# Will this change to a Trainium2 kernel pass its check?

The kernel runs 3 model parts in a row (nomic, lumina, bloom560) on the 8 cores of one Trainium2 chip. It is written with Tile and Bass and kept as a source tree under src/, which a build step joins into one file. The check builds it, runs it in the instruction-level simulator with the race detector on, and compares the outputs with a reference. The source before the change passes.

## The change

~~~diff
--- a/src/bloom560/attend.py
+++ b/src/bloom560/attend.py
@@ -1,4 +1,4 @@
-from src.bloom560.config import CHUNKS, EPS, HEADS, PARTS, PAST, ROWS, SCALE, TOKENS
+from src.bloom560.config import CHUNKS, EPS, GROUPS, HEADS, PARTS, PAST, ROWS, SCALE, TOKENS
 from src.common import exchange, norm, project
 from src.common.kinds import ACT, ALU, AX, BF, F32, P
 def receive(nc, tc, arena, first):
@@ -15,47 +15,55 @@
     project.accumulate(nc, pv[:], ((h[:, c, :], ahead.wqkv[:, 2, c, :]) for c in range(CHUNKS)))
     for i in range(HEADS):
         rows = slice(64 * i, 64 * i + 64)
-        spots = ahead.qblk[rows, i : TOKENS * ROWS : ROWS + 2]
-        nc.vector.tensor_scalar(spots, ps[rows, 0, :], ahead.vecs["b_q"][rows], None, ALU.add)
+        spots = ahead.qblk[rows].rearrange("p (g n) -> p g n", g=GROUPS)[:, :, i :: ROWS + 2]
+        q = ps[rows, 0, :].rearrange("p (g i) -> p g i", g=GROUPS)
+        nc.vector.tensor_scalar(spots, q, ahead.vecs["b_q"][rows], None, ALU.add)
     new_k = arena.tile("b_newk", [P, TOKENS], BF)
     nc.vector.tensor_scalar(new_k[:], ps[:, 1, :], ahead.vecs["b_k"], None, ALU.add)
     new_v = arena.tile("b_newv", [TOKENS, P], BF)
     nc.vector.tensor_tensor(new_v[:], pv[:], ahead.bv[:], ALU.add)
-    return new_k, new_v
+    xb = arena.tile("b_xb", [P, CHUNKS, TOKENS], F32)
+    nc.vector.tensor_tensor(xb[:], x, ahead.vecs["b_o"].unsqueeze(2).to_broadcast([P, CHUNKS, TOKENS]), ALU.add)
+    return new_k, new_v, xb
+def _groups(nc, out, held, moving):
+    for i in range(TOKENS // GROUPS):
+        for g in range(GROUPS):
+            b = g * GROUPS + i
+            nc.tensor.matmul(out[ROWS * g : ROWS * (g + 1)], held(b), moving(b), start=i == 0, stop=i == TOKENS // GROUPS - 1)
 def attend(nc, tc, arena, consts, ahead, new_k, new_v):
-    past, new = arena.bank("bs", [ROWS, PAST]), arena.bank("bn", [ROWS, 1])
-    for b in range(TOKENS):
-        q = ahead.qblk[:, b * ROWS : (b + 1) * ROWS]
-        nc.tensor.matmul(past[:], q, ahead.kt[:, b, :], start=b == 0, stop=b == TOKENS - 1)
-    for b in range(TOKENS):
-        q = ahead.qblk[:, b * ROWS : (b + 1) * ROWS]
-        nc.tensor.matmul(new[:], q, new_k[:, b : b + 1], start=b == 0, stop=b == TOKENS - 1)
-    s = arena.tile("b_s", [ROWS, PAST + 1], F32)
+    past, new = arena.bank("bs", [P, PAST]), arena.bank("bn", [P, 1])
+    q = lambda b: ahead.qblk[:, b * ROWS : (b + 1) * ROWS]
+    _groups(nc, past, q, lambda b: ahead.kt[:, b, :])
+    _groups(nc, new, q, lambda b: new_k[:, b : b + 1])
+    s = arena.tile("b_s", [P, PAST + 1], F32)
     nc.vector.scalar_tensor_tensor(s[:, :PAST], past[:], SCALE, ahead.alibi[:], ALU.mult, ALU.add)
     nc.vector.tensor_scalar(s[:, PAST:], new[:], SCALE, None, ALU.mult)
-    stats = arena.tile("b_stats", [ROWS, 16], F32)
+    stats = arena.tile("b_stats", [P, 16], F32)
     neg, total, inv = stats[:, 0:1], stats[:, 1:2], stats[:, 2:3]
     nc.vector.reduce_max(neg, s[:], AX.X, negate=True)
-    p = arena.tile("b_p", [ROWS, PAST + 1], BF)
+    p = arena.tile("b_p", [P, PAST + 1], BF)
     nc.scalar.activation(p[:], s[:], ACT.Exp, bias=neg, accum_out=total)
+    pt = arena.bank("bt", [P, PARTS, P], BF)
+    for c in range(PARTS):
+        nc.tensor.transpose(pt[:, c, :], p[:, c * P : (c + 1) * P], consts.ident)
+    spots = ahead.pblk[:].rearrange("p c (g n) -> p c g n", g=GROUPS)
+    turned = pt[:].rearrange("p c (g r) -> p c g r", g=GROUPS)
+    for h in range(HEADS):
+        nc.vector.tensor_copy(spots[:, :, :, h :: ROWS + 2], turned[:, :, :, h : 2 * GROUPS : 2])
     nc.vector.reciprocal(inv, total)
-    pt = arena.bank("bt", [P, PARTS, ROWS], BF)
-    for c in range(PARTS):
-        nc.tensor.transpose(pt[:, c, :], p[:, c * P : (c + 1) * P], consts.ident[:ROWS, :ROWS])
-    for c in range(PARTS):
-        spots = ahead.pblk[:, c, :].rearrange("p (b r) -> p b r", r=ROWS)
-        for b in range(TOKENS):
-            nc.vector.tensor_copy(spots[:, b, 2 * b : 2 * b + 2], pt[:, c, 2 * b : 2 * b + 2])
-    pn = arena.tile("b_pn", [ROWS, 2, ROWS], BF)
+    pn = arena.tile("b_pn", [P, 2, P], BF)
     nc.vector.tensor_scalar(pn[:, 0, :TOKENS], ahead.seq, p[:, PAST:], None, ALU.mult)
-    pnt = arena.bank("bn", [TOKENS, ROWS], BF)
-    nc.tensor.transpose(pnt[:], pn[:, 0, :TOKENS], consts.ident[:ROWS, :ROWS])
+    pnt = arena.bank("bn", [TOKENS, P], BF)
+    nc.tensor.transpose(pnt[:], pn[:, 0, :TOKENS], consts.ident)
     nc.vector.tensor_copy(pn[:TOKENS, 1, :], pnt[:])
-    mix = arena.bank("bm", [ROWS, HEADS, 64])
-    pairs = [(pn[:TOKENS, 1, :], new_v[:].rearrange("b (h e) -> b h e", h=HEADS))]
-    pairs += [(ahead.pblk[:, c, b * ROWS : (b + 1) * ROWS], ahead.v[:, b, :, c, :]) for b in range(TOKENS) for c in range(PARTS)]
-    project.accumulate(nc, mix[:], pairs)
-    own = arena.tile("b_mixm", [ROWS, P], BF)
+    mix = arena.bank("bm", [P, HEADS, 64])
+    nc.tensor.matmul(mix[:], pn[:TOKENS, 1, :], new_v[:].rearrange("b (h e) -> b h e", h=HEADS), start=True, stop=False)
+    for n in range(PARTS * TOKENS):
+        g, c, i = n % GROUPS, n // GROUPS % PARTS, n // (GROUPS * PARTS)
+        b = g * GROUPS + i
+        nc.tensor.matmul(mix[ROWS * g : ROWS * (g + 1)], ahead.pblk[:, c, b * ROWS : (b + 1) * ROWS], ahead.v[:, b, :, c, :],
+                         start=False, stop=n >= PARTS * TOKENS - GROUPS)
+    own = arena.tile("b_mixm", [P, P], BF)
     nc.vector.scalar_tensor_tensor(own[:], mix[:].rearrange("r h e -> r (h e)"), inv, ahead.own, ALU.mult, ALU.mult)
     turned = arena.bank("bv", [P, TOKENS])
     nc.tensor.matmul(turned[:], own[:], ahead.seq, start=True, stop=True)
--- a/src/bloom560/config.py
+++ b/src/bloom560/config.py
@@ -1,6 +1,7 @@
 TOKENS, DIM, CHUNKS = 16, 1024, 8
 HEADS, PAST, PARTS = 2, 512, 4
 HID_TILES = 4
-ROWS = TOKENS * HEADS
+GROUPS = 4
+ROWS = 32
 SCALE, EPS = 0.125, 1e-5
 
--- a/src/bloom560/inputs.py
+++ b/src/bloom560/inputs.py
@@ -1,12 +1,14 @@
 import numpy as np
 from src.bloom560.cache import positions
-from src.bloom560.config import CHUNKS, DIM, HEADS, HID_TILES, PARTS, PAST, ROWS, TOKENS
+from src.bloom560.config import CHUNKS, DIM, GROUPS, HEADS, HID_TILES, PARTS, PAST, ROWS, TOKENS
+from src.bloom560.plan import SELECT
 from src.common import vectors
 from src.common.kinds import ALU, BF, F32, P
 def _select():
-    r = np.arange(ROWS)
+    r = np.arange(P)
+    used = r % ROWS < 2 * GROUPS
     own = (r[:, None] % 2 == np.arange(P)[None, :] // 64).astype(np.float32)
-    seq = (r[:, None] // 2 == np.arange(TOKENS)[None, :]).astype(np.float32)
+    seq = (used[:, None] & (r[:, None] // ROWS * 4 + r[:, None] % ROWS // 2 == np.arange(TOKENS)[None, :])).astype(np.float32)
     head = (r[:, None] == r[None, :] % 2).astype(np.float32)
     return np.concatenate([own, seq, head], axis=1)
 class Ahead:
@@ -27,19 +29,19 @@
         nc.gpsimd.memset(self.pblk[:], 0.0)
     def _selections(self, nc, arena, slope):
         table = nc.inline_tensor(_select(), name="b_select")
-        wide = arena.tile("b_sel_f", [ROWS, 176], F32)
+        wide = arena.tile("b_sel_f", [P, SELECT], F32)
         nc.gpsimd.dma_start(out=wide[:], in_=table[:, :])
-        low = arena.tile("b_sel", [ROWS, 176], BF)
+        low = arena.tile("b_sel", [P, SELECT], BF)
         nc.vector.tensor_copy(low[:], wide[:])
         self.own, self.seq = wide[:, 0:P], low[:, P : P + TOKENS]
         two = arena.tile("b_slope", [HEADS, 16], BF)
         nc.gpsimd.dma_start(out=two[:, 0:1], in_=slope.rearrange("(h a) -> h a", a=1))
-        ps = arena.bank("vec", [ROWS, 1])
-        nc.tensor.matmul(ps[:], low[0:HEADS, 144:176], two[:, 0:1], start=True, stop=True)
+        ps = arena.bank("vec", [P, 1])
+        nc.tensor.matmul(ps[:], low[0:HEADS, P + TOKENS :], two[:, 0:1], start=True, stop=True)
         order = np.arange(PAST).reshape(P, PARTS).T.reshape(PAST)
         dist = nc.inline_tensor((order - PAST).astype(np.float32), name="b_dist")
-        self.alibi = arena.tile("b_alibi", [ROWS, PAST], F32)
-        nc.gpsimd.dma_start(out=self.alibi[:], in_=dist.rearrange("(a n) -> a n", a=1).squeeze(0).partition_broadcast(ROWS))
+        self.alibi = arena.tile("b_alibi", [P, PAST], F32)
+        nc.gpsimd.dma_start(out=self.alibi[:], in_=dist.rearrange("(a n) -> a n", a=1).squeeze(0).partition_broadcast(P))
         nc.vector.tensor_scalar(self.alibi[:], self.alibi[:], ps[:], None, ALU.mult)
     def _values(self, arena, stream, v):
         self.v = arena.tile("b_v", [P, TOKENS, HEADS, PARTS, 64], BF)
--- a/src/bloom560/mlp.py
+++ b/src/bloom560/mlp.py
@@ -1,26 +1,29 @@
 from src.bloom560.config import CHUNKS, DIM, EPS, HID_TILES, TOKENS
 from src.common import exchange, norm, project
 from src.common.kinds import ACT, ALU, AX, BF, F32, P
-def mix_out(nc, arena, consts, x, mix, ahead):
+def _wide(cols, chunks):
+    return cols.unsqueeze(2).to_broadcast([P, chunks, TOKENS])
+def mix_out(nc, arena, consts, xb, mix, ahead):
     ps = arena.bank("bq", [P, CHUNKS, TOKENS])
     x2 = arena.tile("b_x2", [P, CHUNKS, TOKENS], F32)
     for d in range(CHUNKS):
         cols = slice(d * P, (d + 1) * P)
         project.accumulate(nc, ps[:, d, :], ((ahead.wo[:, r, cols], mix[:, r, :]) for r in range(CHUNKS)))
-    for d in range(CHUNKS):
-        bias = ahead.vecs["b_o"][:, d : d + 1]
-        nc.vector.scalar_tensor_tensor(x2[:, d, :], ps[:, d, :], bias, x[:, d, :], ALU.add, ALU.add)
+    nc.vector.tensor_tensor(x2[:], ps[:], xb[:], ALU.add)
     h = arena.tile("b_h", [P, CHUNKS, TOKENS], BF)
     norm.layer_norm(nc, arena, consts, "b_ln2", x2[:], CHUNKS, TOKENS, EPS, ahead.vecs["g_m"], ahead.vecs["b_m"], h[:])
-    return x2, h
-def mlp(nc, tc, arena, consts, x2, h, ahead, out):
+    x2b = arena.tile("b_x2b", [P, CHUNKS, TOKENS], F32)
+    nc.vector.tensor_tensor(x2b[:], x2[:], _wide(ahead.vecs["b_down"], CHUNKS), ALU.add)
+    return x2b, h
+def mlp(nc, tc, arena, consts, x2b, h, ahead, out):
     ps = arena.bank("bs", [P, HID_TILES, TOKENS])
     hid = arena.tile("b_hid", [P, HID_TILES, TOKENS], BF)
     for j in range(HID_TILES):
         cols = slice(j * P, (j + 1) * P)
         project.accumulate(nc, ps[:, j, :], ((ahead.up[:, c, cols], h[:, c, :]) for c in range(CHUNKS)))
-    for j in range(HID_TILES):
-        nc.scalar.activation(hid[:, j, :], ps[:, j, :], ACT.Gelu_apprx_tanh, bias=ahead.vecs["b_up"][:, j : j + 1])
+    pre = arena.tile("b_pre", [P, HID_TILES, TOKENS], F32)
+    nc.vector.tensor_tensor(pre[:], ps[:], _wide(ahead.vecs["b_up"], HID_TILES), ALU.add)
+    nc.scalar.activation(hid[:], pre[:], ACT.Gelu_apprx_tanh)
     ps = arena.bank("bq", [P, CHUNKS, TOKENS])
     for d in range(CHUNKS):
         cols = slice(d * P, (d + 1) * P)
@@ -32,9 +35,7 @@
     total = arena.tile("b_sum", [P, CHUNKS, TOKENS], F32)
     nc.vector.tensor_reduce(total[:], parts[:].rearrange("p r c n -> p c n r"), AX.X, ALU.add)
     y = arena.tile("b_y", [P, CHUNKS, TOKENS], BF)
-    for d in range(CHUNKS):
-        bias = ahead.vecs["b_down"][:, d : d + 1]
-        nc.vector.scalar_tensor_tensor(y[:, d, :], total[:, d, :], bias, x2[:, d, :], ALU.add, ALU.add)
+    nc.vector.tensor_tensor(y[:], total[:], x2b[:], ALU.add)
     nat = arena.bank("bt", [TOKENS, CHUNKS, P], BF)
     for d in range(CHUNKS):
         nc.tensor.transpose(nat[:, d, :], y[:, d, :], consts.ident)
--- a/src/bloom560/plan.py
+++ b/src/bloom560/plan.py
@@ -2,12 +2,13 @@
 from src.common.arena import Buf
 from src.common.norm import norm_bufs
 T2, T4 = TOKENS * 2, TOKENS * 4
+SELECT = 128 + TOKENS + 128
 BUFS = [
     Buf("b_vec_rows", 256, "l.ffn", "b.in"),
     Buf("b_vec", 54 * 4, "l.ffn", "b.ffn"),
     Buf("b_bv", 256, "l.ffn", "b.att"),
-    Buf("b_sel_f", 176 * 4, "l.ffn", "b.att"),
-    Buf("b_sel", 176 * 2, "l.ffn", "b.att"),
+    Buf("b_sel_f", SELECT * 4, "l.ffn", "b.att"),
+    Buf("b_sel", SELECT * 2, "l.ffn", "b.att"),
     Buf("b_slope", 64, "l.ffn", "b.att"),
     Buf("b_alibi", PAST * 4, "l.ffn", "b.att"),
     Buf("b_v", TOKENS * 2 * PARTS * 64 * 2, "l.ffn", "b.att"),
@@ -25,11 +26,14 @@
     Buf("b_s", (PAST + 1) * 4, "b.att", "b.att"),
     Buf("b_p", (PAST + 1) * 2, "b.att", "b.att"),
     Buf("b_stats", 64, "b.att", "b.att"),
-    Buf("b_pn", 2 * ROWS * 2, "b.att", "b.att"),
+    Buf("b_pn", 2 * 128 * 2, "b.att", "b.att"),
     Buf("b_mixm", 256, "b.att", "b.att"),
     Buf("b_mixt", T2, "b.att", "b.mix"),
     Buf("b_mixall", 8 * T2, "b.att", "b.mix"),
     Buf("b_x2", CHUNKS * T4, "b.mix", "b.ffn"),
+    Buf("b_xb", CHUNKS * T4, "b.in", "b.mix"),
+    Buf("b_x2b", CHUNKS * T4, "b.mix", "b.ffn"),
+    Buf("b_pre", HID_TILES * T4, "b.ffn", "b.ffn"),
     Buf("b_hid", HID_TILES * T2, "b.ffn", "b.ffn"),
     Buf("b_part", CHUNKS * T4, "b.ffn", "b.ffn"),
     Buf("b_parts", 8 * CHUNKS * T4, "b.ffn", "b.ffn"),
--- a/src/schedule.py
+++ b/src/schedule.py
@@ -119,13 +119,13 @@
             ahead = b_inputs.Ahead(nc, arena, stream, consts, ins, cache)
         with scope("b_in"):
             x = b_attend.receive(nc, tc, arena, first)
-            new = b_attend.project_heads(nc, arena, consts, x, ahead)
+            *new, xb = b_attend.project_heads(nc, arena, consts, x, ahead)
         with scope("l_out"):
             l_out.run(outs[1], consts.pid, x)
         with scope("b_att"):
             mix = b_attend.attend(nc, tc, arena, consts, ahead, *new)
         with scope("b_mix"):
-            x2, h = b_mlp.mix_out(nc, arena, consts, x, mix, ahead)
+            x2, h = b_mlp.mix_out(nc, arena, consts, xb, mix, ahead)
         with scope("b_ffn"):
             b_mlp.mlp(nc, tc, arena, consts, x2, h, ahead, outs[2])
 
~~~

## Review

The diff repacks attention scores from 32 rows to 128 partitions in four groups, through the tiles qblk and pblk and the banks bs, bn, bt, bm. Which lines in src name the banks, the tiles and ROWS, and where are their sizes and lifetimes declared?

~~~text
$ grep -rnE 'qblk|pblk|ROWS|"(bs|bn|bt|bm|bq|bv|vec)"|def bank|b_sel|b_xb|b_x2' src
src/bloom560/config.py:4:ROWS = TOKENS * HEADS
src/bloom560/inputs.py:3:from src.bloom560.config import CHUNKS, DIM, HEADS, HID_TILES, PARTS, PAST, ROWS, TOKENS
src/bloom560/inputs.py:7:    r = np.arange(ROWS)
src/bloom560/inputs.py:24:        self.qblk = arena.tile("b_qblk", [P, TOKENS * ROWS], BF)
src/bloom560/inputs.py:25:        self.pblk = arena.tile("b_pblk", [P, PARTS, TOKENS * ROWS], BF)
src/bloom560/inputs.py:26:        nc.gpsimd.memset(self.qblk[:], 0.0)
src/bloom560/inputs.py:27:        nc.gpsimd.memset(self.pblk[:], 0.0)
src/bloom560/inputs.py:29:        table = nc.inline_tensor(_select(), name="b_select")
src/bloom560/inputs.py:30:        wide = arena.tile("b_sel_f", [ROWS, 176], F32)
src/bloom560/inputs.py:32:        low = arena.tile("b_sel", [ROWS, 176], BF)
src/bloom560/inputs.py:37:        ps = arena.bank("vec", [ROWS, 1])
src/bloom560/inputs.py:41:        self.alibi = arena.tile("b_alibi", [ROWS, PAST], F32)
src/bloom560/inputs.py:42:        nc.gpsimd.dma_start(out=self.alibi[:], in_=dist.rearrange("(a n) -> a n", a=1).squeeze(0).partition_broadcast(ROWS))
src/bloom560/mlp.py:5:    ps = arena.bank("bq", [P, CHUNKS, TOKENS])
src/bloom560/mlp.py:6:    x2 = arena.tile("b_x2", [P, CHUNKS, TOKENS], F32)
src/bloom560/mlp.py:17:    ps = arena.bank("bs", [P, HID_TILES, TOKENS])
src/bloom560/mlp.py:24:    ps = arena.bank("bq", [P, CHUNKS, TOKENS])
src/bloom560/mlp.py:38:    nat = arena.bank("bt", [TOKENS, CHUNKS, P], BF)
src/bloom560/plan.py:1:from src.bloom560.config import CHUNKS, DIM, HID_TILES, PARTS, PAST, ROWS, TOKENS
src/bloom560/plan.py:9:    Buf("b_sel_f", 176 * 4, "l.ffn", "b.att"),
src/bloom560/plan.py:10:    Buf("b_sel", 176 * 2, "l.ffn", "b.att"),
src/bloom560/plan.py:19:    Buf("b_qblk", TOKENS * ROWS * 2, "l.ffn", "b.att"),
src/bloom560/plan.py:20:    Buf("b_pblk", PARTS * TOKENS * ROWS * 2, "l.ffn", "b.att"),
src/bloom560/plan.py:28:    Buf("b_pn", 2 * ROWS * 2, "b.att", "b.att"),
src/bloom560/plan.py:32:    Buf("b_x2", CHUNKS * T4, "b.mix", "b.ffn"),
src/bloom560/attend.py:1:from src.bloom560.config import CHUNKS, EPS, HEADS, PARTS, PAST, ROWS, SCALE, TOKENS
src/bloom560/attend.py:11:    ps = arena.bank("bq", [P, 2, TOKENS])
src/bloom560/attend.py:14:    pv = arena.bank("bv", [TOKENS, P])
src/bloom560/attend.py:18:        spots = ahead.qblk[rows, i : TOKENS * ROWS : ROWS + 2]
src/bloom560/attend.py:26:    past, new = arena.bank("bs", [ROWS, PAST]), arena.bank("bn", [ROWS, 1])
src/bloom560/attend.py:28:        q = ahead.qblk[:, b * ROWS : (b + 1) * ROWS]
src/bloom560/attend.py:31:        q = ahead.qblk[:, b * ROWS : (b + 1) * ROWS]
src/bloom560/attend.py:33:    s = arena.tile("b_s", [ROWS, PAST + 1], F32)
src/bloom560/attend.py:36:    stats = arena.tile("b_stats", [ROWS, 16], F32)
src/bloom560/attend.py:39:    p = arena.tile("b_p", [ROWS, PAST + 1], BF)
src/bloom560/attend.py:42:    pt = arena.bank("bt", [P, PARTS, ROWS], BF)
src/bloom560/attend.py:44:        nc.tensor.transpose(pt[:, c, :], p[:, c * P : (c + 1) * P], consts.ident[:ROWS, :ROWS])
src/bloom560/attend.py:46:        spots = ahead.pblk[:, c, :].rearrange("p (b r) -> p b r", r=ROWS)
src/bloom560/attend.py:49:    pn = arena.tile("b_pn", [ROWS, 2, ROWS], BF)
src/bloom560/attend.py:51:    pnt = arena.bank("bn", [TOKENS, ROWS], BF)
(55 lines in all)
~~~

The listing, cut at 40 of 55 lines, showed plan.py declaring byte sizes and stage spans for b_sel_f, b_sel, b_qblk, b_pblk and b_pn. Which live intervals surround the entries the diff adds, namely b_xb, b_x2b and b_pre, and what else is live in the stages from l.ffn to b.ffn?

~~~text
$ cat -n src/bloom560/plan.py | sed -n '1,50p'
1	from src.bloom560.config import CHUNKS, DIM, HID_TILES, PARTS, PAST, ROWS, TOKENS
2	from src.common.arena import Buf
3	from src.common.norm import norm_bufs
4	T2, T4 = TOKENS * 2, TOKENS * 4
5	BUFS = [
6	    Buf("b_vec_rows", 256, "l.ffn", "b.in"),
7	    Buf("b_vec", 54 * 4, "l.ffn", "b.ffn"),
8	    Buf("b_bv", 256, "l.ffn", "b.att"),
9	    Buf("b_sel_f", 176 * 4, "l.ffn", "b.att"),
10	    Buf("b_sel", 176 * 2, "l.ffn", "b.att"),
11	    Buf("b_slope", 64, "l.ffn", "b.att"),
12	    Buf("b_alibi", PAST * 4, "l.ffn", "b.att"),
13	    Buf("b_v", TOKENS * 2 * PARTS * 64 * 2, "l.ffn", "b.att"),
14	    Buf("b_kt", TOKENS * PAST * 2, "l.att", "b.att"),
15	    Buf("b_wqkv", 3 * CHUNKS * 128 * 2, "l.ffn", "b.att"),
16	    Buf("b_wo", CHUNKS * DIM * 2, "l.out", "b.ffn"),
17	    Buf("b_up", CHUNKS * HID_TILES * 256, "l.out", "b.ffn"),
18	    Buf("b_down", HID_TILES * DIM * 2, "l.out", "b.ffn"),
19	    Buf("b_qblk", TOKENS * ROWS * 2, "l.ffn", "b.att"),
20	    Buf("b_pblk", PARTS * TOKENS * ROWS * 2, "l.ffn", "b.att"),
21	    Buf("b_x", 8 * CHUNKS * T2, "b.in", "b.ffn"),
22	    Buf("b_h", CHUNKS * T2, "b.in", "b.ffn"),
23	    Buf("b_newk", T2, "b.in", "b.att"),
24	    Buf("b_newv", 256, "b.in", "b.att"),
25	    Buf("b_s", (PAST + 1) * 4, "b.att", "b.att"),
26	    Buf("b_p", (PAST + 1) * 2, "b.att", "b.att"),
27	    Buf("b_stats", 64, "b.att", "b.att"),
28	    Buf("b_pn", 2 * ROWS * 2, "b.att", "b.att"),
29	    Buf("b_mixm", 256, "b.att", "b.att"),
30	    Buf("b_mixt", T2, "b.att", "b.mix"),
31	    Buf("b_mixall", 8 * T2, "b.att", "b.mix"),
32	    Buf("b_x2", CHUNKS * T4, "b.mix", "b.ffn"),
33	    Buf("b_hid", HID_TILES * T2, "b.ffn", "b.ffn"),
34	    Buf("b_part", CHUNKS * T4, "b.ffn", "b.ffn"),
35	    Buf("b_parts", 8 * CHUNKS * T4, "b.ffn", "b.ffn"),
36	    Buf("b_sum", CHUNKS * T4, "b.ffn", "b.ffn"),
37	    Buf("b_y", CHUNKS * T2, "b.ffn", "b.ffn"),
38	    Buf("b_out", DIM * 2, "b.ffn", "b.ffn"),
39	    *norm_bufs(Buf, "b_ln1", CHUNKS, TOKENS, "b.in", "b.in"),
40	    *norm_bufs(Buf, "b_ln2", CHUNKS, TOKENS, "b.mix", "b.mix"),
41	]
~~~

The same listing showed tiles and banks obtained through arena.tile and arena.bank in attend.py and inputs.py, and the diff adds entries of type Buf imported from src.common.arena. Where are the class, the placement and the bank map defined, and which code uses them?

~~~text
$ grep -rnE 'Arena|arena import|banks|class Buf|def (tile|bank|place|pack|close|open)|BUFS|STAGES|stages|scope\(' src
src/main.py:16:def tile_stack_nomic_lumina_bloom560_kernel(tc, ins, outs):
src/bloom560/plan.py:2:from src.common.arena import Buf
src/bloom560/plan.py:5:BUFS = [
src/schedule.py:2:from src.banks import BANKS, STAGES
src/schedule.py:11:from src.common.arena import Arena, Buf
src/schedule.py:41:        tc.tile_pool(name="banks", bufs=1, space=bass.MemoryType.PSUM) as psum,
src/schedule.py:43:        bufs = consts_mod.BUFS + n_plan.BUFS + l_plan.BUFS + b_plan.BUFS + PAGES
src/schedule.py:44:        arena = Arena(tc, sbuf, psum, bufs, BANKS, STAGES)
src/schedule.py:48:        with scope("n_in"):
src/schedule.py:60:        with scope("n_qkv"), tc.manual_schedule(engines={ENG.PE, ENG.Activation, ENG.DVE}):
src/schedule.py:63:        with scope("n_in"):
src/schedule.py:66:        with scope("n_att"):
src/schedule.py:68:        with scope("l_mod"):
src/schedule.py:71:        with scope("n_mix"):
src/schedule.py:79:        with scope("n_ffn"):
src/schedule.py:82:        with scope("l_ahead"):
src/schedule.py:88:        with scope("n_ln2"):
src/schedule.py:91:        with scope("l_in"):
src/schedule.py:94:        with scope("n_rest"), tc.issue_after(last.ins):
src/schedule.py:96:        with scope("l_qkv"):
src/schedule.py:102:        with scope("n_out"):
src/schedule.py:106:        with scope("l_att"):
src/schedule.py:108:        with scope("b_keys"):
src/schedule.py:110:        with scope("l_mix"):
src/schedule.py:113:        with scope("l_ffn"):
src/schedule.py:118:        with scope("b_ahead"):
src/schedule.py:120:        with scope("b_in"):
src/schedule.py:123:        with scope("l_out"):
src/schedule.py:125:        with scope("b_att"):
src/schedule.py:127:        with scope("b_mix"):
src/schedule.py:129:        with scope("b_ffn"):
src/banks.py:1:from src.common.arena import Banks
src/banks.py:2:STAGES = ["n.in", "n.qkv", "n.att", "n.mix", "n.ffn", "n.ln2", "l.in", "n.rest", "l.qkv", "l.att", "l.mix", "l.ffn",
src/common/norm.py:16:    def close(self, eps):
src/common/arena.py:3:class Buf(NamedTuple):
src/common/arena.py:18:def layout(bufs, stages, limit):
src/common/arena.py:19:    when = {s: i for i, s in enumerate(stages)}
src/common/arena.py:37:class Arena:
src/common/arena.py:38:    def __init__(self, tc, sbuf, psum, bufs, banks, stages):
src/common/arena.py:40:        self.at = layout(bufs, stages, tc.nc.sbuf_bytes_remaining - 1024)
(54 lines in all)
~~~

The grep placed Buf, layout and Arena in src/common/arena.py and BANKS in src/banks.py; plan.py gave stage spans b.in, b.att, b.mix, b.ffn. Hazards named: SBUF bytes, PSUM bank size and sharing, lost waits, partial PSUM groups. How does layout place buffers and refuse overflow?

~~~text
$ cat -n src/common/arena.py | sed -n '1,70p'
1	from typing import NamedTuple
2	from src.common.kinds import BANK, F32
3	class Buf(NamedTuple):
4	    name: str
5	    nbytes: int
6	    first: str
7	    last: str
8	class Banks(NamedTuple):
9	    first: int
10	    size: int
11	    slots: int
12	ORDERS = (
13	    lambda size, life: (-size,),
14	    lambda size, life: (-size * life,),
15	    lambda size, life: (-life, -size),
16	    lambda size, life: (-(size > 4096), -life, -size),
17	)
18	def layout(bufs, stages, limit):
19	    when = {s: i for i, s in enumerate(stages)}
20	    spans = [(b.name, -(-b.nbytes // 64) * 64, when[b.first], when[b.last]) for b in bufs]
21	    assert len({s[0] for s in spans}) == len(spans) and all(lo <= hi for _, _, lo, hi in spans)
22	    best, least = None, limit + 1
23	    for order in ORDERS:
24	        placed, top = [], 0
25	        for name, size, lo, hi in sorted(spans, key=lambda s: (order(s[1], s[3] - s[2] + 1), s)):
26	            spot = 0
27	            for start, end in sorted((s, s + n) for _, s, n, l, h in placed if l <= hi and h >= lo):
28	                if start - spot >= size:
29	                    break
30	                spot = max(spot, end)
31	            placed.append((name, spot, size, lo, hi))
32	            top = max(top, spot + size)
33	        if top < least:
34	            best, least = {name: spot for name, spot, *_ in placed}, top
35	    assert best is not None, f"the plan does not fit in {limit} bytes"
36	    return best
37	class Arena:
38	    def __init__(self, tc, sbuf, psum, bufs, banks, stages):
39	        self.tc, self.nc, self._sbuf, self._psum = tc, tc.nc, sbuf, psum
40	        self.at = layout(bufs, stages, tc.nc.sbuf_bytes_remaining - 1024)
41	        self.size = {b.name: b.nbytes for b in bufs}
42	        self.banks = banks
43	    def tile(self, name, shape, dtype, bufs=1):
44	        return self._sbuf.tile(list(shape), dtype, name=name, tag=name, bufs=bufs, offset=self.at[name])
45	    def bank(self, name, shape, dtype=F32):
46	        first, size, slots = self.banks[name]
47	        full = [*shape]
48	        return self._psum.tile(full, dtype, name=name, tag=f"{name}_{size}", bufs=slots, offset=first * BANK,
49	                               padded_shape=None)
~~~

The grep showed BANKS and STAGES imported from src/banks.py. The diff widens banks bs, bn and bm to 128 partitions, widens bt, which already had 128 partitions, from 32 to 128 columns per part, and keeps pnt in bn. Which physical bank and size does each of these names get, and which stages share it?

~~~text
$ cat -n src/banks.py | sed -n '1,30p'
1	from src.common.arena import Banks
2	STAGES = ["n.in", "n.qkv", "n.att", "n.mix", "n.ffn", "n.ln2", "l.in", "n.rest", "l.qkv", "l.att", "l.mix", "l.ffn",
3	          "l.out", "b.in", "b.att", "b.mix", "b.ffn"]
4	BANKS = {
5	    "xt": Banks(0, 1, 2), "qk": Banks(2, 1, 2), "turn": Banks(4, 1, 2),
6	    "vec": Banks(7, 1, 1), "mod": Banks(6, 1, 1),
7	    **{f"{key}{i}": Banks(at + i, 1, 1) for key, at in (("ms", 0), ("qk", 2), ("turn", 4)) for i in range(2)},
8	    "score0": Banks(0, 2, 1), "score1": Banks(2, 2, 1), "st0": Banks(4, 1, 1), "st1": Banks(5, 1, 1),
9	    "mix0": Banks(6, 1, 1), "mix1": Banks(7, 1, 1),
10	    "acc6": Banks(0, 2, 1), "r_acc": Banks(2, 2, 1), "r_gate": Banks(4, 1, 1), "r_up": Banks(5, 1, 1), "turned": Banks(7, 1, 1),
11	    "n_glu": Banks(5, 1, 2), "acc": Banks(0, 3, 1), "acc_other": Banks(3, 3, 1), "glu": Banks(6, 1, 2),
12	    "kt": Banks(3, 1, 2), "bq": Banks(0, 1, 1), "bv": Banks(1, 1, 1), "bs": Banks(2, 1, 1), "bn": Banks(3, 1, 1),
13	    "bt": Banks(4, 1, 1), "bm": Banks(5, 1, 1), "stat": Banks(6, 1, 2),
14	}
~~~

The diff rewrites _select and Ahead in inputs.py, and the listing showed qblk and pblk zeroed by gpsimd at lines 26 and 27. What surrounds those lines: the tile shapes, the vecs slices used for b_o, b_up and b_down, and the values layout?

~~~text
$ cat -n src/bloom560/inputs.py | sed -n '1,60p'
1	import numpy as np
2	from src.bloom560.cache import positions
3	from src.bloom560.config import CHUNKS, DIM, HEADS, HID_TILES, PARTS, PAST, ROWS, TOKENS
4	from src.common import vectors
5	from src.common.kinds import ALU, BF, F32, P
6	def _select():
7	    r = np.arange(ROWS)
8	    own = (r[:, None] % 2 == np.arange(P)[None, :] // 64).astype(np.float32)
9	    seq = (r[:, None] // 2 == np.arange(TOKENS)[None, :]).astype(np.float32)
10	    head = (r[:, None] == r[None, :] % 2).astype(np.float32)
11	    return np.concatenate([own, seq, head], axis=1)
12	class Ahead:
13	    def __init__(self, nc, arena, stream, consts, ins, keys):
14	        get = lambda key: ins["bloom560_" + key]
15	        self.vecs = vectors.columns(nc, arena, consts, "b_vec", [
16	            (k, get(k)) for k in ("g_a", "b_a", "b_q", "b_k", "b_o", "g_m", "b_m", "b_up", "b_down")
17	        ])
18	        self.bv = arena.tile("b_bv", [TOKENS, P], BF)
19	        nc.gpsimd.dma_start(out=self.bv[:], in_=get("b_v").rearrange("(a n) -> a n", a=1).squeeze(0).partition_broadcast(TOKENS))
20	        self._selections(nc, arena, get("slope"))
21	        self.kt = keys.kt
22	        self._values(arena, stream, get("v_past"))
23	        self._weights(arena, stream, get)
24	        self.qblk = arena.tile("b_qblk", [P, TOKENS * ROWS], BF)
25	        self.pblk = arena.tile("b_pblk", [P, PARTS, TOKENS * ROWS], BF)
26	        nc.gpsimd.memset(self.qblk[:], 0.0)
27	        nc.gpsimd.memset(self.pblk[:], 0.0)
28	    def _selections(self, nc, arena, slope):
29	        table = nc.inline_tensor(_select(), name="b_select")
30	        wide = arena.tile("b_sel_f", [ROWS, 176], F32)
31	        nc.gpsimd.dma_start(out=wide[:], in_=table[:, :])
32	        low = arena.tile("b_sel", [ROWS, 176], BF)
33	        nc.vector.tensor_copy(low[:], wide[:])
34	        self.own, self.seq = wide[:, 0:P], low[:, P : P + TOKENS]
35	        two = arena.tile("b_slope", [HEADS, 16], BF)
36	        nc.gpsimd.dma_start(out=two[:, 0:1], in_=slope.rearrange("(h a) -> h a", a=1))
37	        ps = arena.bank("vec", [ROWS, 1])
38	        nc.tensor.matmul(ps[:], low[0:HEADS, 144:176], two[:, 0:1], start=True, stop=True)
39	        order = np.arange(PAST).reshape(P, PARTS).T.reshape(PAST)
40	        dist = nc.inline_tensor((order - PAST).astype(np.float32), name="b_dist")
41	        self.alibi = arena.tile("b_alibi", [ROWS, PAST], F32)
42	        nc.gpsimd.dma_start(out=self.alibi[:], in_=dist.rearrange("(a n) -> a n", a=1).squeeze(0).partition_broadcast(ROWS))
43	        nc.vector.tensor_scalar(self.alibi[:], self.alibi[:], ps[:], None, ALU.mult)
44	    def _values(self, arena, stream, v):
45	        self.v = arena.tile("b_v", [P, TOKENS, HEADS, PARTS, 64], BF)
46	        flat, src = self.v[:].rearrange("p b h c e -> p b h (c e)"), positions(v)
47	        stream.load(self.v, [(flat[:, :, h, :], src[:, :, h, :]) for h in range(HEADS)])
48	    def _weights(self, arena, stream, get):
49	        wide = lambda key: get(key).rearrange("(c p) n -> p c n", p=P)
50	        self.wqkv = arena.tile("b_wqkv", [P, 3, CHUNKS, P], BF)
51	        stream.load(self.wqkv, [(self.wqkv[:, i], wide("w_" + key)) for i, key in enumerate("qkv")])
52	        self.wo = arena.tile("b_wo", [P, CHUNKS, DIM], BF)
53	        self.up = arena.tile("b_up", [P, CHUNKS, HID_TILES * P], BF)
54	        self.down = arena.tile("b_down", [P, HID_TILES, DIM], BF)
55	        for tile, key in ((self.wo, "w_o"), (self.up, "w_up"), (self.down, "w_down")):
56	            stream.load(tile, [(tile[:], wide(key))])
~~~

The three results showed layout placing by stage overlap and asserting a total top, each bank starting at its number times BANK, and lines 24-27 zeroing the block tiles. From schedule.py line 118 on: in which order are b_in, l_out and b_att issued, and which sections are manual?

~~~text
$ cat -n src/schedule.py | sed -n '76,132p'
76	            blocks = pages.load()
77	            x1t, x1 = n_mix.first_norm(nc, arena, consts, "n", ps[:, : n_config.DIM], own[:], n_cols, n_rows)
78	            xr1t, xr1 = n_mix.first_norm(nc, arena, consts, "nr", ps_rest[:, : n_config.DIM], own_rest[:], n_cols, n_rows)
79	        with scope("n_ffn"):
80	            acc = arena.bank("acc6", [128, 1024])
81	            glu.run(nc, arena, "n", "n_glu", x1t, blocks, len(blocks), [(acc, slice(0, n_config.MAIN), 1)], n_config.DIM)
82	        with scope("l_ahead"):
83	            turns = l_tables.make(nc, arena, stream, consts, ins, l_vecs)
84	            mod, scale_a, scale_m = l_mod.columns(nc, arena, consts, every)
85	            gate_a, gate_m = l_mod.gates(nc, arena, every)
86	            halves = l_weights.load_qkv(stream, ins)
87	            wf, bias, bv = l_fold.fold(nc, arena, halves, scale_a, *l_mod.shift_low(nc, arena, mod))
88	        with scope("n_ln2"):
89	            y = arena.tile("n_y", [128, n_config.DIM], consts.ident.dtype)
90	            n_mix.last_norm(nc, arena, "n", acc[:, : n_config.DIM], x1, n_rows, y[:])
91	        with scope("l_in"):
92	            x, last = l_normed.normed_input(nc, tc, arena, consts, y)
93	            stream.hold(x[:])
94	        with scope("n_rest"), tc.issue_after(last.ins):
95	            y_rest = n_rest.run(nc, arena, consts, xr1t, xr1, blocks, n_rows)
96	        with scope("l_qkv"):
97	            q, k = l_qkv.Heads(nc, arena, pipe, consts, x, wf, bias, turns).run(tc)
98	        wo = l_weights.out_pages(stream, ins)
99	        pages = stream_mod.Pages(l_weights.mlp_pages(stream, ins))
100	        pages.load(1)
101	        cache = b_cache.Keys(arena, stream, ins["bloom560_k_past"])
102	        with scope("n_out"):
103	            for i, (t, first_row) in enumerate(((y, n_config.SKIP), (y_rest, 0))):
104	                part = Gather(tc, f"n_out_{i}", t, t.shape[0], n_config.DIM)
105	                part.run(outs[0][first_row : first_row + 8 * part.rows, :], consts.pid, x[:])
106	        with scope("l_att"):
107	            recv = l_attend.attend(nc, tc, arena, pipe, consts, q, k, x, wf, bv)
108	        with scope("b_keys"):
109	            cache.turn(nc, consts)
110	        with scope("l_mix"):
111	            x2, h2 = l_mix.run(nc, arena, consts, recv, wo, gate_a, y, scale_m, mod)
112	            pages.load(2)
113	        with scope("l_ffn"):
114	            both = l_mlp.both_tokens(nc, tc, arena, h2)
115	            y = l_mlp.mlp(nc, tc, arena, x2, both, pages, gate_m)
116	            first = l_output.first_tokens(nc, arena, consts, y)
117	            l_out = Gather(tc, "l_out", y, l_config.BLOCK, l_config.DIM)
118	        with scope("b_ahead"):
119	            ahead = b_inputs.Ahead(nc, arena, stream, consts, ins, cache)
120	        with scope("b_in"):
121	            x = b_attend.receive(nc, tc, arena, first)
122	            new = b_attend.project_heads(nc, arena, consts, x, ahead)
123	        with scope("l_out"):
124	            l_out.run(outs[1], consts.pid, x)
125	        with scope("b_att"):
126	            mix = b_attend.attend(nc, tc, arena, consts, ahead, *new)
127	        with scope("b_mix"):
128	            x2, h = b_mlp.mix_out(nc, arena, consts, x, mix, ahead)
129	        with scope("b_ffn"):
130	            b_mlp.mlp(nc, tc, arena, consts, x2, h, ahead, outs[2])
~~~

STAGES in banks.py puts l.out before b.in, while the diff context issues l_out after b_in, where b_xb is now written. Which Buf entries in src are live in l.out or l.ffn, and so may or may not share bytes with b_xb and the wider tiles?

~~~text
$ grep -rnE 'Buf\(.*"(l\.out|l\.ffn|l\.mix|n\.in|n\.rest|b\.ffn)"\)|PAGES|"l\.[a-z]+", *"b\.|"(l|b)\.out"' src
src/bloom560/plan.py:6:    Buf("b_vec_rows", 256, "l.ffn", "b.in"),
src/bloom560/plan.py:7:    Buf("b_vec", 54 * 4, "l.ffn", "b.ffn"),
src/bloom560/plan.py:8:    Buf("b_bv", 256, "l.ffn", "b.att"),
src/bloom560/plan.py:9:    Buf("b_sel_f", 176 * 4, "l.ffn", "b.att"),
src/bloom560/plan.py:10:    Buf("b_sel", 176 * 2, "l.ffn", "b.att"),
src/bloom560/plan.py:11:    Buf("b_slope", 64, "l.ffn", "b.att"),
src/bloom560/plan.py:12:    Buf("b_alibi", PAST * 4, "l.ffn", "b.att"),
src/bloom560/plan.py:13:    Buf("b_v", TOKENS * 2 * PARTS * 64 * 2, "l.ffn", "b.att"),
src/bloom560/plan.py:14:    Buf("b_kt", TOKENS * PAST * 2, "l.att", "b.att"),
src/bloom560/plan.py:15:    Buf("b_wqkv", 3 * CHUNKS * 128 * 2, "l.ffn", "b.att"),
src/bloom560/plan.py:16:    Buf("b_wo", CHUNKS * DIM * 2, "l.out", "b.ffn"),
src/bloom560/plan.py:17:    Buf("b_up", CHUNKS * HID_TILES * 256, "l.out", "b.ffn"),
src/bloom560/plan.py:18:    Buf("b_down", HID_TILES * DIM * 2, "l.out", "b.ffn"),
src/bloom560/plan.py:19:    Buf("b_qblk", TOKENS * ROWS * 2, "l.ffn", "b.att"),
src/bloom560/plan.py:20:    Buf("b_pblk", PARTS * TOKENS * ROWS * 2, "l.ffn", "b.att"),
src/bloom560/plan.py:21:    Buf("b_x", 8 * CHUNKS * T2, "b.in", "b.ffn"),
src/bloom560/plan.py:22:    Buf("b_h", CHUNKS * T2, "b.in", "b.ffn"),
src/bloom560/plan.py:32:    Buf("b_x2", CHUNKS * T4, "b.mix", "b.ffn"),
src/bloom560/plan.py:33:    Buf("b_hid", HID_TILES * T2, "b.ffn", "b.ffn"),
src/bloom560/plan.py:34:    Buf("b_part", CHUNKS * T4, "b.ffn", "b.ffn"),
src/bloom560/plan.py:35:    Buf("b_parts", 8 * CHUNKS * T4, "b.ffn", "b.ffn"),
src/bloom560/plan.py:36:    Buf("b_sum", CHUNKS * T4, "b.ffn", "b.ffn"),
src/bloom560/plan.py:37:    Buf("b_y", CHUNKS * T2, "b.ffn", "b.ffn"),
src/bloom560/plan.py:38:    Buf("b_out", DIM * 2, "b.ffn", "b.ffn"),
src/schedule.py:35:PAGES = [Buf("page", stream_mod.PAGES * stream_mod.PAGE, "n.in", "l.ffn")]
src/schedule.py:43:        bufs = consts_mod.BUFS + n_plan.BUFS + l_plan.BUFS + b_plan.BUFS + PAGES
src/banks.py:3:          "l.out", "b.in", "b.att", "b.mix", "b.ffn"]
src/common/stream.py:3:PAGES = 9
src/common/stream.py:24:        return self.arena.tile("page", [P, PAGE // 2], BF, bufs=PAGES)
src/common/consts.py:17:    Buf("c_f32", 4 * P * 4, "n.in", "b.ffn"),
src/common/consts.py:18:    Buf("c_bf", 4 * P * 2, "n.in", "b.ffn"),
src/common/consts.py:19:    Buf("c_mask", 8, "n.in", "b.ffn"),
src/common/consts.py:20:    Buf("c_ones_f", P * 4, "n.in", "b.ffn"),
src/common/consts.py:21:    Buf("c_ones_b", P * 2, "n.in", "b.ffn"),
src/nomic/plan.py:9:    Buf("n_own_r", DIM * 2, "n.att", "n.rest"),
src/nomic/plan.py:10:    Buf("n_vec_rows", 256, "n.in", "n.in"),
src/nomic/plan.py:11:    Buf("n_vec", 12 * 4, "n.in", "n.rest"),
src/nomic/plan.py:12:    *[Buf(f"n_row_{k}", DIM * 2, "n.att", "n.rest") for k in ("g_a", "b_a", "g_m", "b_m")],
src/nomic/plan.py:27:    Buf("n_recv", 8 * BLOCK * 2, "n.att", "n.rest"),
src/nomic/plan.py:32:    Buf("n_y", DIM * 2, "n.ln2", "l.mix"),
(62 lines in all)
~~~

attend.py lines 26-32 used matmul outputs at partition 0 with 32 rows; the diff writes rows 32*g of a 128-row bank with groups interleaved. Which lines in lib decide legal output partitions, the column position in the array and the start flag's zeroing?

~~~text
$ grep -rnE 'tile_position|zero_region|pending_zero|accumulat.*(group|region)|base_partition\(' lib/concourse
(library or docs, not printed)
~~~

The listing, cut at 40 of 62 lines, showed Bloom entries but no Lumina entries; schedule.py lines 120-124 issue b_in before l_out reads y. In lumina's source, which Buf lines carry spans, and does y last to or past b.in, where b_xb begins?

~~~text
$ grep -rnE 'Buf\(' src/lumina
src/lumina/plan.py:6:    Buf("l_vec_rows", 256, "n.in", "n.in"),
src/lumina/plan.py:7:    Buf("l_vec", 24 * 4, "n.in", "l.qkv"),
src/lumina/plan.py:8:    *[Buf(f"l_{k}_nat", TILES * 32 * 2, "n.mix", "n.mix") for k in ("cos", "sin")],
src/lumina/plan.py:9:    *[Buf(f"l_{k}_wide", TILES * 256, "n.mix", "n.mix") for k in ("cos", "sin")],
src/lumina/plan.py:10:    *[Buf(f"l_{k}", TOKENS * 2, "n.mix", "n.mix") for k in ("cos", "sin")],
src/lumina/plan.py:11:    Buf("l_cond", CHUNKS * 2, "n.in", "n.att"),
src/lumina/plan.py:12:    Buf("l_wmod", 2 * 3 * MOD_COLS * 256, "n.in", "n.qkv"),
src/lumina/plan.py:13:    Buf("l_mymod", MOD_COLS * 4, "n.in", "n.mix"),
src/lumina/plan.py:14:    Buf("l_modrow", 512, "n.in", "n.mix"),
src/lumina/plan.py:15:    Buf("l_modrows", 512, "n.in", "n.ffn"),
src/lumina/plan.py:16:    Buf("l_mod", 72 * 4, "n.in", "l.ffn"),
src/lumina/plan.py:17:    *[Buf(f"l_gate_{k}", DIM * 2, "n.ffn", "l.out") for k in "am"],
src/lumina/plan.py:18:    Buf("l_scale1", 2 * CHUNKS * 4, "n.in", "l.ffn"),
src/lumina/plan.py:19:    Buf("l_mod0b", CHUNKS * 2, "n.mix", "n.ln2"),
src/lumina/plan.py:20:    Buf("l_mod0w", CHUNKS * 256, "n.mix", "n.ln2"),
src/lumina/plan.py:21:    *[Buf(f"l_w{h}", HALF_CHUNKS * 3 * COLS * 2, "n.mix", "n.ln2") for h in range(2)],
src/lumina/plan.py:22:    Buf("l_wf", HALF_CHUNKS * 3 * COLS * 2, "n.ffn", "l.att"),
src/lumina/plan.py:23:    Buf("l_fold", 2 * 3 * COLS * 4, "n.mix", "n.ln2"),
src/lumina/plan.py:24:    Buf("l_bqk", 3 * 4, "n.ffn", "l.qkv"),
src/lumina/plan.py:25:    Buf("l_bv", COLS * 2, "n.ffn", "l.att"),
src/lumina/plan.py:26:    Buf("l_hat", HALF_CHUNKS * BLOCK * 2, "l.in", "l.in"),
src/lumina/plan.py:27:    Buf("l_xn", HALF_CHUNKS * BLOCK * 2, "l.in", "l.qkv"),
src/lumina/plan.py:28:    Buf("l_xall", 8 * HALF_CHUNKS * BLOCK * 2, "l.in", "l.att"),
src/lumina/plan.py:29:    *[Buf(f"l_{k}{i}", 512 * 2, "l.qkv", "l.qkv") for k in ("raw", "sq", "ta", "tb", "nrm") for i in range(2)],
src/lumina/plan.py:30:    *[Buf(f"l_rms{i}", 512 * 4, "l.qkv", "l.qkv") for i in range(2)],
src/lumina/plan.py:31:    *[Buf(f"l_{k}_{g}", TOKENS * 2, "n.mix", "l.qkv") for k in ("cos", "sin") for g in ("q", "k", "qk")],
src/lumina/plan.py:32:    Buf("l_gains", 4 * 2, "n.mix", "n.mix"),
src/lumina/plan.py:33:    Buf("l_swapped", 4 * 4, "n.mix", "n.mix"),
src/lumina/plan.py:34:    Buf("l_eps", 4, "n.in", "l.qkv"),
src/lumina/plan.py:35:    *[Buf(f"l_{k}{h}", TOKENS * 2, "l.qkv", "l.att") for k in "qk" for h in range(HEADS)],
src/lumina/plan.py:36:    Buf("l_v", TILES * HEADS * 256, "l.att", "l.att"),
src/lumina/plan.py:38:    *[Buf(f"l_send{i}", 8 * BLOCK * 2, "l.att", "l.mix") for i in range(3)],
src/lumina/plan.py:39:    *[Buf(f"l_recv{i}", 8 * BLOCK * 2, "l.att", "l.mix") for i in range(2)],
src/lumina/plan.py:40:    Buf("l_pair", 4 * BLOCK * 2, "l.mix", "l.mix"),
src/lumina/plan.py:41:    Buf("l_x2", DIM * 4, "l.mix", "l.out"),
src/lumina/plan.py:42:    Buf("l_hat2", DIM * 2, "l.mix", "l.mix"),
src/lumina/plan.py:43:    Buf("l_h2", CHUNKS * BLOCK * 2, "l.mix", "l.ffn"),
src/lumina/plan.py:44:    Buf("l_h2both", 2 * CHUNKS * BLOCK * 2, "l.mix", "l.ffn"),
src/lumina/plan.py:45:    Buf("l_part", DIM * 2, "l.ffn", "l.out"),
src/lumina/plan.py:46:    Buf("l_parts", DIM * 2, "l.ffn", "l.out"),
(42 lines in all)
~~~

Of the 42 matching lines in src/lumina, 40 were printed, all from plan.py between lines 6 and 46, and y was not shown. Which entries start in l.ffn and outlast l.out, so that b_xb from the diff may meet y, and does any matmul in src already write a partial row range, as the diff's groups do?

~~~text
$ grep -rnE 'Buf\(f?"l_[^"]*", .*"l\.ffn", |Buf\("l_[^"]*", .*, "b\.|Buf\(f?"l_(y|first|out)|matmul\([a-z_0-9]+\[[^],]*[a-zA-Z0-9]|tile_position' src
src/common/attention.py:63:            last = nc.tensor.matmul(ps[64:65, t * P : (t + 1) * P], low[:, t : t + 1], self.consts.ident, start=True, stop=True)
src/lumina/plan.py:45:    Buf("l_part", DIM * 2, "l.ffn", "l.out"),
src/lumina/plan.py:46:    Buf("l_parts", DIM * 2, "l.ffn", "l.out"),
src/lumina/plan.py:47:    Buf("l_y", DIM * 2, "l.ffn", "b.in"),
src/lumina/plan.py:48:    Buf("l_first", 8 * 16 * 2, "l.out", "b.in"),
~~~

The diff's context imports exchange from src.common, and plan.py gives b_mixall the span b.att to b.mix, inside that of the new b_xb, and b_parts the span b.ffn, after it. Does src/common/exchange.py make a sender wait for the receiver's earlier tile?

~~~text
$ cat -n src/common/exchange.py | sed -n '1,64p'
1	GROUP = [list(range(8))]
2	def _broadcast(tc, pairs, **pattern):
3	    outs = [out for out, _ in pairs]
4	    with tc.collective(replica_groups=GROUP, shared_outs=outs, sems=1) as cc:
5	        (got,) = cc.sems
6	        total = sum(cc.remote_dma_broadcast_einops(out, in_, remote_sem=got, **pattern) for out, in_ in pairs)
7	        return cc.wait_inc(got, total, acquire=outs)
8	def all_to_all(tc, pairs, pattern):
9	    return _broadcast(tc, pairs, rearrange=pattern)
10	def all_gather(tc, out, in_, pattern):
11	    return _broadcast(tc, [(out, in_)], repeat=pattern)
~~~

The grep showed l_y lasting to b.in, so stage overlap with b_xb keeps them apart, and showed one existing partial-row matmul, attention.py line 63 at partition 64. exchange.py showed tc.collective and wait_inc with acquire=outs. Open: partition 96, the collective's internals and the SBUF total. Does the check on the changed kernel pass?

## Verdict

1. The change spreads scores over 128 rows in four groups of 32 and folds b_o and b_down into the new tiles b_xb and b_x2b.
2. Packing: token b=4g+i sits at column 128g+34i+h of qblk, and at row 32g+2i+h. The matmuls, pblk copies and _select use that same map. Unused rows have zero columns, their seq is zero, and their softmax is finite. Closed on inputs.py 24-27 and the diff.
3. PSUM: bs needs 512*4=2048 bytes and bt 4*128*2=1024. banks.py 12-13 gives bs, bn, bt, bm banks 2, 3, 4, 5. Each group starts its own rows; in mix a full-height start precedes all partial sums.
4. SBUF: arena.py 25-30 separates buffers with intersecting spans. b_xb spans b.in to b.mix, l_y ends at b.in (lumina/plan.py 47), so l_out at schedule.py 124 still reads intact bytes. b_pn, b_sel and b_sel_f are enlarged to their new shapes.
5. Open: the total against the limit at arena.py 40 was not computed; growth is likely small.
6. Open: exchange.py 4-7 shows no readiness handshake, so remote writes over shifted placements likely rely on tc.collective.
7. Weighing most, open: matmul output at partition 96. attention.py 63 shows 64; 96 is likely legal for 32 rows. The kernel likely passes.

Forecast: passes.

## The check

~~~text
tile_stack_nomic_lumina_bloom560.py: 44 modules, 1724 lines
Relative error of output 0 in the simulator: 3.900e-03
Relative error of output 1 in the simulator: 4.542e-03
Relative error of output 2 in the simulator: 6.032e-03
1 passed
~~~

## What the pass rests on

The run passed with all three outputs within tolerance, which answers the question on passing and left partition 96 harmless here. The new tiles b_xb and b_x2b hold data in separate buffers. In lib/concourse/tile.py, how does a second tile of one tag obtain its slot, and when is the older one released?

~~~text
$ grep -rnE 'tile slot|release|overlap|bufs=1|tag' lib/concourse/tile.py
(library or docs, not printed)
~~~

The previous question on slots may also be answered by prose, since lib may keep part of Tile in Rust. Which pages in docs speak of a tile waiting for its slot, of release after the last reader, and of tiles placed at one offset?

~~~text
$ grep -rnE 'tile slot|releas|last (use|reader|read)|offset=|deadlock' docs
(library or docs, not printed)
~~~

tile.py showed no slot rule; the docs listing pointed to 02-tile.md, line 48 on offsets and first writes and line 246 on releases that depend on all accessors. What exactly does a first write on an earlier tile's bytes wait for, and is there a rule for an instruction that reads that tile?

~~~text
$ cat -n docs/trainium-docs/programming-models/02-tile.md | sed -n '40,68p'
(library or docs, not printed)
~~~

The break under consideration places the b_down sum in the b_x2 buffer instead of b_x2b, so one instruction would read and write across two tiles of one tag. In src as it now stands, which lines name b_x2, b_x2b and b_xb, and does each occur once?

~~~text
$ grep -rnE 'b_x2|x2b|b_xb|\bxb\b' src
src/bloom560/mlp.py:6:def mix_out(nc, arena, consts, xb, mix, ahead):
src/bloom560/mlp.py:8:    x2 = arena.tile("b_x2", [P, CHUNKS, TOKENS], F32)
src/bloom560/mlp.py:12:    nc.vector.tensor_tensor(x2[:], ps[:], xb[:], ALU.add)
src/bloom560/mlp.py:15:    x2b = arena.tile("b_x2b", [P, CHUNKS, TOKENS], F32)
src/bloom560/mlp.py:16:    nc.vector.tensor_tensor(x2b[:], x2[:], _wide(ahead.vecs["b_down"], CHUNKS), ALU.add)
src/bloom560/mlp.py:17:    return x2b, h
src/bloom560/mlp.py:18:def mlp(nc, tc, arena, consts, x2b, h, ahead, out):
src/bloom560/mlp.py:38:    nc.vector.tensor_tensor(y[:], total[:], x2b[:], ALU.add)
src/bloom560/plan.py:33:    Buf("b_x2", CHUNKS * T4, "b.mix", "b.ffn"),
src/bloom560/plan.py:34:    Buf("b_xb", CHUNKS * T4, "b.in", "b.mix"),
src/bloom560/plan.py:35:    Buf("b_x2b", CHUNKS * T4, "b.mix", "b.ffn"),
src/bloom560/attend.py:25:    xb = arena.tile("b_xb", [P, CHUNKS, TOKENS], F32)
src/bloom560/attend.py:26:    nc.vector.tensor_tensor(xb[:], x, ahead.vecs["b_o"].unsqueeze(2).to_broadcast([P, CHUNKS, TOKENS]), ALU.add)
src/bloom560/attend.py:27:    return new_k, new_v, xb
src/schedule.py:122:            *new, xb = b_attend.project_heads(nc, arena, consts, x, ahead)
src/schedule.py:128:            x2, h = b_mlp.mix_out(nc, arena, consts, xb, mix, ahead)
~~~

02-tile.md lines 48 and 62 answered the waiting question: for SBUF or PSUM tiles placed with offset=, a first write waits for the last use of tiles written before it at those bytes, and an instruction reading one and writing the other stops the build. mlp.py line 15 occurs once. Does placing x2b on the bytes of x2 make the build find that cycle?

The separate buffer b_x2b is the choice under test. At mlp.py line 16 one vector instruction reads x2 and writes x2b, so both must be live together. If x2b takes the name b_x2, it gets the same tag, one slot and the same offset (arena.py line 44). The write then waits for the release of x2, and that release waits for the same instruction as a reader of x2. The build should end in a cycle of waits before any core runs.

~~~diff
--- a/src/bloom560/mlp.py
+++ b/src/bloom560/mlp.py
@@ -12,7 +12,7 @@
     nc.vector.tensor_tensor(x2[:], ps[:], xb[:], ALU.add)
     h = arena.tile("b_h", [P, CHUNKS, TOKENS], BF)
     norm.layer_norm(nc, arena, consts, "b_ln2", x2[:], CHUNKS, TOKENS, EPS, ahead.vecs["g_m"], ahead.vecs["b_m"], h[:])
-    x2b = arena.tile("b_x2b", [P, CHUNKS, TOKENS], F32)
+    x2b = arena.tile("b_x2", [P, CHUNKS, TOKENS], F32)
     nc.vector.tensor_tensor(x2b[:], x2[:], _wide(ahead.vecs["b_down"], CHUNKS), ALU.add)
     return x2b, h
 def mlp(nc, tc, arena, consts, x2b, h, ahead, out):
~~~

Deadlock at the build: Tile's scheduler reports a wait for the tile slot of b_x2 that the instruction at mlp.py line 16 itself must release, and the simulator never starts.

~~~text
tile_stack_nomic_lumina_bloom560.py: 44 modules, 1724 lines
E   concourse.bass_interp.DeadlockException: Deadlock detected!
E   Tile b_x2_6541 (needed by I-6542, InstTensorTensor from src/bloom560/mlp.py:16) is waiting for a slot of tag 'b_x2' (without tag= or offset=, a tile's tag is its name) of pool 'arena' (bufs=1); all of that tag's slots are held by b_x2_6442.
E   If the tiles on a line above must be live at the same time, raise bufs= for their tag or give some of them another tag.
E   If tiles on the same bytes must be live at the same time, give one of them other bytes, for example with offset= or a larger ring window.
Core 0 deadlocked waiting for tile slot b_x2_6541 (space=SB, bytes=65536, tag=Some("b_x2_arena_95")) in I-6542
(cores stuck: [0]; every core's waits and its program are in check.log)
1 failed
~~~

## Why

The changed kernel passed the check on all three outputs. In its src/bloom560/mlp.py, line 16 is one instruction that reads x2 and writes x2b. The plan gives b_x2 and b_x2b the same span, b.mix to b.ffn, and layout in src/common/arena.py keeps buffers with intersecting spans on separate bytes. When x2b took the name b_x2, the build ended in a deadlock: line 16 waited for the only slot of tag b_x2, held by the earlier tile x2, which it also reads. The runs isolate this buffer choice alone, not the four row groups, partition 96, the wider PSUM tiles or the span of b_xb. In these runs, an instruction reading one tile and writing another held with the two on separate bytes and failed with both in one slot.

Read before the verdict: src/bloom560/plan.py:1-50, src/common/arena.py:1-70, src/banks.py:1-30, src/bloom560/inputs.py:1-60, src/schedule.py:76-132, src/common/exchange.py:1-64.
